# Will this change to a Trainium2 kernel pass its check?

The kernel runs 3 model parts in a row (fnetb, mingru, cerebras) on the 8 cores of one Trainium2 chip. It is written with Tile and Bass and kept as a source tree under src/, which a build step joins into one file. The check builds it, runs it in the instruction-level simulator with the race detector on, and compares the outputs with a reference. The source before the change passes.

## The change

~~~diff
--- a/src/common/consts.py
+++ b/src/common/consts.py
@@ -2,7 +2,7 @@
 from src.common.arena import BF, F32
 from src.common.tick import wait
 PLAN = {
-    "ident32": ("const", 0, (128, 128), F32), "ident": ("const", 512, (128, 128), BF), "ones": ("const", 1984, (1, 128), BF), "hello": ("const", 2240, (16, 16), BF),
+    "ident32": ("const", 0, (128, 128), F32), "ident": ("const", 512, (128, 128), BF), "ones": ("const", 1984, (1, 128), BF), "hello": ("act", 38528, (16, 96), BF),
 }
 def load(core):
     c = core
--- a/src/common/exchange.py
+++ b/src/common/exchange.py
@@ -23,6 +23,7 @@
         self.hidden = [tick(f"hidden_in{n}") for n in range(3)]
         self.rows, self.stats, self.slices, self.calm = (tick(n) for n in ("rows_in", "stats_in", "slices_in", "calm"))
         self.hello = tick("hello")
+        self.probes = [tick(f"probe{i}") for i in range(24)]
         self.root = [tick(f"root{i}") for i in range(3)]
         self.reads = dict.fromkeys(range(8), 0)
     def to_pair(self, arrived, read, theirs, mine):
@@ -81,4 +82,14 @@
         self.arms(send, lambda rank: c.POOL.wait_ge(self.hello.sem, 16))
         c.holds(c.dve, t)
         c.holds(c.pool, t)
+    def probe(self, i):
+        c, t = self.core, self.core.mem["hello"]
+        sems = self.probes[8 * i : 8 * i + 8]
+        send = lambda arm, rank: self.transfer(arm, 0, sems[rank], t[:, 32 + 32 * i + 4 * rank : 36 + 32 * i + 4 * rank], t[:, 0:4])
+        def landed(rank):
+            if rank == 0:
+                for r in range(1, 8):
+                    c.POOL.wait_ge(sems[r].sem, 16 if r < 4 else 8)
+        self.arms(send, landed)
+        c.holds(c.pool, t)
 
--- a/src/schedule.py
+++ b/src/schedule.py
@@ -100,6 +100,7 @@
     joined = carry.join(c, scan.ends(c))
     sided = sides.end(c, mem["xt1"], begun)
     carry.exchange(c, joined)
+    c.links.probe(0)
     c.stream.pump()
     prepared = trail.prepare(c, sided)
     c.keys.flip("aaaaaaaaaa")
@@ -162,6 +163,7 @@
     mixed = mix.cached(c, ready)
     preload(c, F.Gelu_apprx_tanh)
     mix.exchange(c, mixed)
+    c.links.probe(1)
     c.holds(c.pool, c.parts[0][0])
 def dense_part(c):
     output.exchange(c, output.project(c))
~~~

## Review

The change moves the tile hello to the region act at offset 38528 with 96 columns and adds probes that write into it. This read is to find out how exchange.py builds transfers, arms and the present hello exchange.

~~~text
$ cat -n src/common/exchange.py | sed -n '1,80p'
1	from concourse.libnrt import PhysicalAddress
2	from concourse.replica_groups import get_dma_mask_from_physical, logical_to_physical_core_id
3	from src.common.tick import Tick, wait
4	ARMS = 128
5	def route(arm, rank):
6	    there = PhysicalAddress.from_phys(logical_to_physical_core_id(arm.logical - arm.logical % 8 + rank))
7	    return dict(pid=there.pnc, routing_id=there.rid, dma_engine_mask=get_dma_mask_from_physical(arm.pa.phys, there.phys))
8	def engines(to):
9	    return bin(to["dma_engine_mask"]).count("1")
10	def share_out(arm, rank):
11	    to, narrow = route(arm, rank), min(route(arm, r)["dma_engine_mask"] for r in range(8))
12	    if to["dma_engine_mask"] != narrow:
13	        to["dma_engine_mask"] &= ~narrow
14	    assert engines(to) == 8, to
15	    return to
16	class Links:
17	    def __init__(self, core):
18	        tick = lambda name: Tick(core.tc, name, fresh=True)
19	        self.core = core
20	        self.sent, self.lent, self.cast, self.read = (tick(n) for n in ("sent", "lent", "cast", "read"))
21	        self.pair, self.shared = ([tick(f"{n}{e}") for e in range(4)] for n in ("pair", "shared"))
22	        self.ends, self.mix, self.x = (tick(n) for n in ("ends_in", "mix_in", "x_in"))
23	        self.hidden = [tick(f"hidden_in{n}") for n in range(3)]
24	        self.rows, self.stats, self.slices, self.calm = (tick(n) for n in ("rows_in", "stats_in", "slices_in", "calm"))
25	        self.hello = tick("hello")
26	        self.root = [tick(f"root{i}") for i in range(3)]
27	        self.reads = dict.fromkeys(range(8), 0)
28	    def to_pair(self, arrived, read, theirs, mine):
29	        c = self.core
30	        for arm in c.POOL.switch_core_id(n=ARMS):
31	            c.POOL.remote_dma(theirs, mine, arrived.sem, read.sem, **route(arm, arm.logical % 8 ^ 1))
32	        arrived.arrives(16)
33	        read.arrives(16)
34	        return c.pool.by(c.POOL.nop())
35	    def gather(self, arrived, theirs, mine, settle=True):
36	        c, G = self.core, self.core.POOL
37	        G.remote_dma_broadcast_einops(theirs, mine, arrived.sem, self.cast.sem, repeat="R p f -> S p R f")
38	        self.cast.arrives(G.remote_dma_broadcast_local_sem_inc)
39	        arrived.arrives(16)
40	        if settle:
41	            wait(G, *self.cast.now)
42	        c.pool.by(G.nop())
43	    def arms(self, send, landed=None):
44	        c, after = self.core, dict(self.reads)
45	        for arm in c.POOL.switch_core_id(n=ARMS):
46	            rank = arm.logical % 8
47	            after[rank] = self.reads[rank] + send(arm, rank)
48	            if landed:
49	                if after[rank]:
50	                    c.POOL.wait_ge(self.read.sem, after[rank])
51	                landed(rank)
52	        self.reads = after
53	        return c.pool.by(c.POOL.nop())
54	    def transfer(self, arm, rank, arrived, theirs, mine, by=route):
55	        to = by(arm, rank)
56	        self.core.POOL.remote_dma(theirs, mine, arrived.sem, self.read.sem, **to)
57	        return engines(to)
58	    def fan_out(self, arrived, theirs, mine, await_=(), calm=False):
59	        c, G, transfer = self.core, self.core.POOL, self.transfer
60	        def send(arm, rank):
61	            return sum(transfer(arm, r, arrived, theirs, mine(r), share_out) for r in range(8)) if rank == 0 else 0
62	        def landed(rank):
63	            if calm:
64	                G.nop().then_inc(self.calm.sem, 1)
65	            for tick in await_:
66	                G.wait_ge(tick.sem, 8)
67	        count = self.arms(send, landed if await_ else None)
68	        if calm:
69	            c.marks["rows"] = (self.calm, self.calm.arrives(1))
70	        return count
71	    def to_root(self, i, theirs, mine):
72	        G, arrived = self.core.POOL, self.root[i]
73	        send = lambda arm, rank: self.transfer(arm, 0, arrived, theirs(rank), mine)
74	        return self.arms(send, lambda rank: G.wait_ge(arrived.sem, 96) if rank == 0 else None)
75	    def greet(self, after):
76	        c, t = self.core, self.core.mem["hello"]
77	        v = c.dve.by(c.DVE.memset(t[:, 0:8], 0.0))
78	        wait(c.POOL, c.dve, v)
79	        wait(c.POOL, *after)
80	        send = lambda arm, rank: self.transfer(arm, rank ^ 1, self.hello, t[:, 8:16], t[:, 0:8])
~~~

Lines 75 to 80 show greet writing columns 0 to 8 of hello and sending to rank ^ 1; line 74 has the root counter wait for 96. Placement depends on the other tiles in the region act. This grep is to list the source lines that place a tile in act or name hello or greet.

~~~text
$ grep -rnE '"act"|hello|greet' src
src/schedule.py:45:    c.links.greet(c.table[1].now)
src/common/arena.py:3:REGION = {"const": (0, 7168), "keys": (7168, 49152), "values": (56320, 49152), "ring": (105472, 67584), "act": (173056, 39744)}
src/common/core.py:11:        self.pe, self.act, self.dve, self.pool = (Tick(tc, n) for n in ("pe", "act", "dve", "pool"))
src/common/shared.py:3:    "xt0": ("act", 0, (128, 2, 6, 128), BF), "xt1": ("act", 3072, (128, 2, 6, 128), BF), "hidden": ("act", 6144, (128, 12, 256), BF),
src/common/shared.py:4:    "send": ("act", 12288, (128, 768), BF), "rows": ("act", 13824, (128, 768), BF), "keep": ("act", 15360, (128, 768), BF),
src/common/shared.py:5:    **{f"recv{e}": ("act", 16896 + 1536 * e, (128, 768), BF) for e in range(4)},
src/common/shared.py:6:    "stat": ("act", 39424, (128, 8), F32), "raw": ("act", 39456, (128, 12), F32), "spare": ("act", 39520, (128, 8), F32),
src/common/shared.py:7:    "square_sums": ("act", 39552, (128, 2), F32), "diag": ("act", 13824, (128, 128), BF),
src/common/consts.py:5:    "ident32": ("const", 0, (128, 128), F32), "ident": ("const", 512, (128, 128), BF), "ones": ("const", 1984, (1, 128), BF), "hello": ("const", 2240, (16, 16), BF),
src/common/exchange.py:25:        self.hello = tick("hello")
src/common/exchange.py:75:    def greet(self, after):
src/common/exchange.py:76:        c, t = self.core, self.core.mem["hello"]
src/common/exchange.py:80:        send = lambda arm, rank: self.transfer(arm, rank ^ 1, self.hello, t[:, 8:16], t[:, 0:8])
src/common/exchange.py:81:        self.arms(send, lambda rank: c.POOL.wait_ge(self.hello.sem, 16))
src/fnetb/plan.py:7:    "wide": ("values", LATER + 9216, (128, 768), F32), "gain_row": ("act", 23040, (1, 768), BF), "bias_row": ("act", 24576, (1, 768), BF),
src/mingru/plan.py:10:    "step_t": ("act", 35680, (12, 128), F32), "steps_t": ("act", 31584, (12, 8, 128), F32), "opened": ("act", 3072, (128, 2, 256), BF),
src/cerebras/plan.py:6:    "row_in": ("act", 16896, (64, 768), BF), "rows_in": ("act", 23040, (64, 768), BF), "stat_in": ("act", 39584, (64, 8), F32),
src/cerebras/plan.py:7:    "all_mix": ("act", 26112, (128, 8, 192), BF),
src/cerebras/plan.py:8:    "all_x": ("act", 18432, (128, 8, 102), F32), "x_sent": ("act", 29600, (128, 102), F32), "h_t": ("act", 3072, (128, 12, 64), BF), "q_t": ("act", 4608, (128, 192), BF),
src/cerebras/plan.py:9:    "k_t": ("act", 4992, (128, 192), BF), "qk": ("act", 5376, (128, 192), F32), "new_v": ("act", 36608, (64, 384), BF),
src/cerebras/plan.py:10:    "spread": ("act", 37376, (64, 3, 64), BF), "scores": ("act", 0, (128, 192), F32), "weights": ("act", 768, (64, 384), F32),
src/cerebras/plan.py:11:    "fourfold": ("act", 23040, (64, 3, 4, 128), BF), "weights_t": ("act", 34656, (128, 4, 192), BF), "mix_t": ("act", 36192, (128, 192), BF),
src/cerebras/plan.py:12:    "x_own": ("act", 37760, (128, 192), F32), "end_bias": ("act", 30368, (1, 192), BF),
src/cerebras/plan.py:13:    "x_slice": ("act", 30752, (128, 192), BF), "peak": ("act", 31136, (64, 16), F32), "y_own": ("act", 31200, (128, 192), BF),
src/cerebras/plan.py:14:    "wide_rows": ("act", 31584, (128, 1536), BF), "h2_t": ("act", 0, (128, 12, 128), BF), "hidden3": ("act", 3072, (128, 6, 128), BF),
src/cerebras/plan.py:15:    **{f"all_hidden{n}": ("act", 6144 + 4096 * n, (128, 8, 256), BF) for n in range(3)},
~~~

The act list shows x_own at 37760 with 192 float columns, ending at 38528 where hello would begin, and stat beginning at 39424. The 24 new fresh ticks need semaphores. This read is to find out how Tick allocates them and what wait does.

~~~text
$ cat -n src/common/tick.py | sed -n '1,60p'
1	class Tick:
2	    def __init__(self, tc, name, fresh=False):
3	        self.sem = tc.alloc_semaphore(name, fresh=fresh)
4	        self.name, self.n, self.base, self.seen = name, 0, 0, {}
5	    def by(self, ins, k=1):
6	        ins.then_inc(self.sem, k)
7	        self.n += k
8	        return self.n
9	    def arrives(self, k):
10	        self.n += k
11	        return self.n
12	    @property
13	    def now(self):
14	        return self, self.n
15	def wait(eng, tick, value):
16	    if value > max(tick.base, tick.seen.get(id(eng), 0)):
17	        eng.wait_ge(tick.sem, value - tick.base)
18	        tick.seen[id(eng)] = value
19	def waits(eng, pairs):
20	    for tick, value in pairs:
21	        wait(eng, tick, value)
~~~

Whether the 24 new ticks fit also depends on how the core makes Links and others. This read is to find out what core.py creates, in which order, and what holds does.

~~~text
$ cat -n src/common/core.py | sed -n '1,80p'
1	from src.common.arena import Arena
2	from src.common.columns import Columns
3	from src.common.exchange import Links
4	from src.common.stream import Stream
5	from src.common.tick import Tick
6	class Core:
7	    def __init__(self, tc, ins, outs):
8	        self.tc, self.nc, self.ins, self.outs = tc, tc.nc, ins, outs
9	        nc = tc.nc
10	        self.PE, self.ACT, self.DVE, self.POOL, self.SP = nc.tensor, nc.scalar, nc.vector, nc.gpsimd, nc.sync
11	        self.pe, self.act, self.dve, self.pool = (Tick(tc, n) for n in ("pe", "act", "dve", "pool"))
12	        self.first, self.early, self.small, self.late = (Tick(tc, n) for n in ("first", "early", "small", "late"))
13	        self.table = [Tick(tc, f"table{i}") for i in range(7)]
14	        self.mem = Arena(nc)
15	        self.bank = self.mem.banks
16	        self.columns = Columns(self)
17	        self.stream = Stream(self)
18	        self.links = Links(self)
19	        self.listed = [self.pe, self.act, self.dve, self.pool, self.first, self.early, self.small, self.late]
20	        self.listed += self.table + self.stream.ticks
21	        self.together = [self.first, self.early, self.small, self.late, *self.table]
22	        self.free = {}
23	        self.marks = {}
24	        self.evacuated = [[] for _ in range(8)]
25	        self.kept = 0
26	        self.held = {}
27	    def section(self, name):
28	        return Section(self, name)
29	    def holds(self, tick, *tensors):
30	        assert tick.n > tick.base, tick.name
31	        self.held.update({(id(t), tick.name): (tick, tick.n, t) for t in tensors})
32	    def names(self, *names):
33	        return [self.mem[n] for n in names]
34	class Section:
35	    def __init__(self, core, name):
36	        self.core, self.name = core, name
37	    def __enter__(self):
38	        c = self.core
39	        for t in c.listed:
40	            t.base, t.seen = t.n, {}
41	        self.done, c.held = {}, {}
42	        self.ctx = c.tc.tile_critical(name=self.name, done=self.done)
43	        return self.ctx.__enter__()
44	    def __exit__(self, *error):
45	        c = self.core
46	        for tick, n, t in c.held.values():
47	            n = tick.n if tick in c.together else n
48	            self.done.setdefault((tick.sem, n - tick.base), []).append(t[:])
49	        for t in c.listed:
50	            if t.n > t.base:
51	                self.done.setdefault((t.sem, t.n - t.base), [])
52	        return self.ctx.__exit__(*error)
~~~

Section in core.py shows that ticks outside c.listed, which include those of Links, get no base reset. Earlier lines did not show how a fresh semaphore is allocated. This grep is to find out where the libraries define alloc_semaphore, the fresh option and a limit on the number of semaphores.

~~~text
$ grep -rnE 'def alloc_semaphore|fresh\b|fresh=|NUM_SEM|max_sem|num_semaphores|out of semaphores|get_dma_mask_from_physical' lib/concourse
(library or docs, not printed)
~~~

Grep pointed to lines 734 to 749 of tile_rust.pyi. This read is to find out what they say of fresh ids.

~~~text
$ cat -n lib/concourse/tile_rust.pyi | sed -n '722,770p'
(library or docs, not printed)
~~~

Lines 734 to 747 say a semaphore from alloc_semaphore, fresh or not, is cleared at the close of the context unless free_semaphores does so earlier in a critical section, so an increment of probes on rank 0 for its own transfer, which no line awaits, is a hazard. Whether an unawaited increment is an error at the clear is decided in the simulator. This grep is to find out where the libraries check a semaphore clear against outstanding increments.

~~~text
$ grep -rnE '[Ss]emaphore race|sem(aphore)?_race|unordered (increment|clear)|clear.*(race|ordered)|race.*semaphore' lib/concourse
(library or docs, not printed)
~~~

The grep in lib pointed to rdh_allgather.py line 444, which links the drain before exit to the clear of a semaphore. This grep is to find out whether bass_interp.py says anything about a clear at close or an increment that was not waited for.

~~~text
$ grep -rnE 'sem_clear|cleanup_on_exit|cleared (at|when) (the )?(context|close)|still in flight|never waited|un-?awaited|not waited' lib/concourse/bass_interp.py
(library or docs, not printed)
~~~

The semantics of remote_dma decide what the read counter proves about arrival. This grep is to find out where the stubs hold the remote_dma docstring, its size limits and its local semaphore meaning.

~~~text
$ grep -rnE 'def (remote_dma|remote_dma_broadcast_einops|get_dma_mask_from_physical|logical_to_physical_core_id)\b|local_sem.*(read|sent|source)|race.detector.*(clear|semaphore)|semaphore.*race.detector' lib/concourse
(library or docs, not printed)
~~~

The grep of bass_interp.py pointed to line 5051, which speaks of a handshake never waited for. This read is to find out what the simulator checks at the end of a kernel.

~~~text
$ cat -n lib/concourse/bass_interp.py | sed -n '5030,5075p'
(library or docs, not printed)
~~~

Lines 5050 to 5054 say that check_outstanding_dma, on by default, raises after the simulation if nothing waited for an increment that came from a handshake, another core or a DMA. The grep for the remote_dma docstring pointed to bass_core_rust.pyi line 242. This read is to find out what the local and remote counts prove.

~~~text
$ cat -n lib/concourse/bass_core_rust.pyi | sed -n '240,286p'
(library or docs, not printed)
~~~

The same grep pointed to tile.py lines 738 to 743 and 1108, where local_sem is described. This read is to find out whether Tile itself waits for a remote arrival on a kernel's own semaphore before the close clears it.

~~~text
$ cat -n lib/concourse/tile.py | sed -n '722,775p'
(library or docs, not printed)
~~~

The tile.py lines, on wait_inc of a collective, say that a local_sem= slot rises through this core's own sends after these have read their sources. No line that was read waits for the increment that core 0 sends to itself. Does the check raise on that unawaited increment, or on something else?

## Verdict

1. The change moves hello to act 38528 and adds 24 fresh ticks and two probes in which each rank sends four columns to rank 0.
2. Memory: hello takes 96*2 = 192 bytes, 38528 to 38720. x_own ends at 37760+192*4 = 38528; stat starts at 39424. No printed act row overlaps. Destinations start at column 32+32i+4*rank and reach at most 96; greet's columns 0 to 16 stay apart.
3. Counts: each sender has its own semaphore per probe. The waits for 16 (r below 4) and 8 fit to_root's 96 = 4*16+4*8, but the width of each pair stays open.
4. Weightiest: rank 0 also sends to itself on sems[0]. The landed function waits for r in 1 to 7 and leaves out 0. The wait on read in arms (exchange.py 50) likely proves that the source was read, not that sems[0] arrived. Earlier, to_root's 96 included the self transfer. Links ticks are absent from c.listed, so Section adds no such wait. By tile_rust.pyi 735 the semaphore is cleared at close unless it was freed earlier, and by bass_interp.py 5050 the default check_outstanding_dma raises if nothing waited for a DMA's increment. The clear is unordered with that increment: likely a semaphore race.

Forecast: semaphore race.

## The check

~~~text
tile_stack_fnetb_mingru_cerebras.py: 50 modules, 1679 lines
E   concourse.bass_interp.WorkerRaceCondition: Worker process crashed during simulation: 1 (exit code 1)
E   Worker 1 raised bass_rust.SemaphoreRace: Pool (I-12059) clears semaphore 145:probe0 from 16 to 0 but is not ordered after these increments of it, which may then land after it:
E     core 0 (I-3443) (incremented it to 16)
1 failed
~~~

## Finding the cause

The output answers that Pool clears probe0 on core 0 while nothing orders the clear after the increment to 16 that came from core 0 itself. Both calls of probe share the loop that leaves rank 0 out. Does the check pass once that loop also waits for the semaphore of rank 0?

SemaphoreRace names Pool I-12059, which clears semaphore 145:probe0 from 16 to 0, and the increment to 16 by core 0 (I-3443). In probe in exchange.py each arm sends to rank 0 and raises sems[rank], so the arm of rank 0 raises its own sems[0] by 16. The function landed, which the change added, loops over range(1, 8) and thus waits for sems[1] to sems[7] but not for sems[0]. The wait on read in arms watches the other counter of the transfer and, as the message shows, does not order the clear after the arrival. At the close the semaphore is cleared, and the arrival may land after that. probe(1) has the same gap on probe8, which the message does not name.

~~~diff
--- a/src/common/exchange.py
+++ b/src/common/exchange.py
@@ -88,7 +88,7 @@
         send = lambda arm, rank: self.transfer(arm, 0, sems[rank], t[:, 32 + 32 * i + 4 * rank : 36 + 32 * i + 4 * rank], t[:, 0:4])
         def landed(rank):
             if rank == 0:
-                for r in range(1, 8):
+                for r in range(8):
                     c.POOL.wait_ge(sems[r].sem, 16 if r < 4 else 8)
         self.arms(send, landed)
         c.holds(c.pool, t)
~~~

The check likely passes: Pool on rank 0 now waits for 16 on probe0 and on probe8 before the close, so each clear follows the self increment. The message shows that probe0 reaches 16, so that wait can be met. The widths for the other ranks likely fit their waits.

~~~text
tile_stack_fnetb_mingru_cerebras.py: 50 modules, 1679 lines
Relative error of output 0 in the simulator: 3.646e-03
Relative error of output 1 in the simulator: 6.453e-03
Relative error of output 2 in the simulator: 7.478e-03
1 passed
~~~

## Why

In src/common/exchange.py, each rank's arm in probe sends columns of the tile hello to rank 0 and names sems[rank], so rank 0 also sends to itself. The function landed looped over range(1, 8) and left out sems[0]; the wait on read in arms stood in both runs. The first run raised SemaphoreRace: Pool clears probe0 from 16 to 0 without being ordered after core 0's increment of it to 16. With range(8) as the sole edit, the check passed. That edit added the waits for probe0 and probe8 together, so the runs do not isolate whether probe8 alone would have failed.

In these runs, the check failed at the clear of probe0 while landed skipped rank 0's transfer to itself, and passed once Pool on rank 0 waited for that transfer's arrival count too.

Read before the verdict: src/common/exchange.py:1-80, src/common/tick.py:1-60, src/common/core.py:1-80, lib/concourse/tile_rust.pyi:722-770, lib/concourse/bass_interp.py:5030-5075, lib/concourse/bass_core_rust.pyi:240-286, lib/concourse/tile.py:722-775.
